# Will this change to a Trainium2 kernel pass its check?

The kernel runs 3 model parts in a row (unet, mamba780, pythia1b) on the 8 cores of one Trainium2 chip. It is written with Tile and Bass and kept as a source tree under src/, which a build step joins into one file. The check builds it, runs it in the instruction-level simulator with the race detector on, and compares the outputs with a reference. The source before the change passes.

## The change

~~~diff
--- a/src/mamba/gate.py
+++ b/src/mamba/gate.py
@@ -1,8 +1,12 @@
 from src.common.kernel import ACT, ALU, BF
 from src.mamba.config import MINE
-def silu(k, c, bank):
+def copy_z(k, c, bank):
     k.act.wait_ge(k.sem("mj.pe"), 9 - c)
-    k.act.activation(k.sb["sz"][:, c], bank[:, 0:MINE], ACT.Silu, scale=k.sb["rst"][:, c : c + 1]).then_inc(k.sem("mg.ac"), 1)
+    k.act.wait_ge(k.sem("mn.pool"), 1)
+    k.act.activation(k.sb["sz"][:, c], bank[:, 0:MINE], ACT.Identity, scale=k.sb["rst"][:, c : c + 1]).then_inc(k.sem("mg.z"), 1)
+def silu(k, c):
+    k.act.wait_ge(k.sem("mg.z"), 3 - c)
+    k.act.activation(k.sb["sz"][:, c], k.sb["sz"][:, c], ACT.Silu).then_inc(k.sem("mg.ac"), 1)
 def gate(k, c, bank):
     s, v, a = k.sb, k.dve, k.act
     v.wait_ge(k.sem("ms.pe"), 10 - 2 * c)
--- a/src/mamba/plan.py
+++ b/src/mamba/plan.py
@@ -25,8 +25,7 @@
     ("dx", (P, 18), F32), ("dl", (P, 18), F32), ("dt", (P, 18), F32), ("da", (P, 18), F32), ("na", (P, 6), F32), ("nrl", (P, 18), F32),
     ("tot", (P, 18), F32), ("er", (P, 18), F32), ("de", (P, 18), F32), ("et", (P, 18), F32), ("ssq", (P, 3), F32),
     ("ssg", (P, 8, 3), F32), ("rs", (P, 3), F32), ("rs24", (24, 1), F32), ("selx", (P, 4, OUT_B), F32)])
-EARLY = UNET_LOADS
-FIRST = EARLY + 1
+FIRST = UNET_LOADS
 L_Z, L_ZX, L_U, L_UX, L_BC, L_BCX, L_DT, L_DTX, L_O = range(FIRST, FIRST + 9)
 LOADS = FIRST + 9
 def _rows(dst, src):
--- a/src/pythia/plan.py
+++ b/src/pythia/plan.py
@@ -1,6 +1,7 @@
 from src.common.arena import pack
 from src.common.kernel import BF, F32, P
-from src.mamba.plan import EARLY, LOADS as MAMBA_LOADS
+from src.mamba.plan import LOADS as MAMBA_LOADS
+from src.unet.plan import EARLY
 from src.pythia.config import CHUNKS, HEAD, NROWS, OWN, TOK, UP
 PLAN = pack("PK", 0, [("kT", (P, 2, TOK, 128), BF), ("pwq", (P, CHUNKS, HEAD), BF), ("pwk", (P, CHUNKS, HEAD), BF), ("pwv", (P, CHUNKS, HEAD), BF),
                       ("vp", (P, TOK, HEAD), BF)])
@@ -17,7 +18,7 @@
 PLAN += pack("MA", 7680, [("rv", (P, 8, 2 * TOK), F32), ("y2row", (TOK, 2048), BF), ("po", (P, CHUNKS, TOK), F32), ("ysl", (P, 2, TOK), F32),
                           ("y2s", (TOK, HEAD), BF), ("lnst", (TOK, 24), F32), ("lnmv", (TOK, 2), F32), ("lnr", (TOK, 1), F32), ("smx", (TOK, 4), F32)])
 L_KP = EARLY
-L_Q, L_K, L_V, L_VP, L_UP0, L_UP1, L_PO, L_DN0, L_DN1 = range(MAMBA_LOADS, MAMBA_LOADS + 9)
+L_K, L_Q, L_V, L_VP, L_UP0, L_UP1, L_PO, L_DN0, L_DN1 = range(MAMBA_LOADS, MAMBA_LOADS + 9)
 def _thirds(dst, src, cuts):
     return [(dst[:, a:b], src[:, a:b]) for a, b in zip(cuts, cuts[1:])]
 def _rows(x):
--- a/src/schedule.py
+++ b/src/schedule.py
@@ -17,39 +17,41 @@
     load.vectors(k)
     k.act.wait_ge(arrival(k, 0, "B"), 16)
     prep.dmas(k)
-    p_prep.dmas(k)
     conv.convolve1(k)
     after_gather(k, 0)
-    stream.issue(k, unet.L_C2, weights[unet.L_C2 : unet.L_KS])
+    stream.issue(k, unet.L_C2, weights[unet.L_C2 : unet.EARLY])
+    stream.issue(k, pythia.L_KP, pythia.early(k))
     conv.block2(k)
     prep.columns(k, k.ps[7])
     prep.diagonals(k)
-    k.pe.wait_ge(k.sem("un.h"), 2)
-    p_prep.columns(k, k.ps[1])
     after_gather(k, 1)
-    stream.issue(k, unet.L_KS, weights[unet.L_KS :])
-    stream.issue(k, pythia.L_KP, pythia.early(k))
+    stream.issue(k, unet.L_KS, weights[unet.EARLY :])
+    inputs = mamba.loads(k)
+    stream.issue(k, mamba.L_Z, inputs[0:2])
     conv.convolve2(k)
     conv.block3(k)
-    k.pe.wait_ge(k.sem("pp.dv"), 1)
-    p_prep.keys(k, (k.ps[0], k.ps[1]))
-    k.pe.wait_ge(k.sem("pk.ac"), 6)
+    p_prep.dmas(k)
     after_gather(k, 2)
-    stream.issue(k, mamba.FIRST, mamba.loads(k))
+    stream.issue(k, mamba.L_U, inputs[2:])
     stream.issue(k, mamba.L_O, mamba.output_loads(k))
+    stream.issue(k, pythia.L_K, pythia.resident(k, "k"))
     attention.run(k)
     conv.send(k, 3, "gB", 256)
     prep.gains(k)
     prep.repeats(k)
+    k.pe.wait_ge(k.sem("un.h"), 8)
+    p_prep.columns(k, k.ps[5])
+    p_prep.keys(k, (k.ps[0], k.ps[1]))
     after_gather(k, 3)
     stream.issue(k, pythia.L_Q, pythia.resident(k, "q"))
     output.project(k)
 def mamba_layer(k, y0):
     b = k.ps
     after_gather(k, 4)
-    stream.issue(k, pythia.L_K, pythia.resident(k, "kvp"))
+    stream.issue(k, pythia.L_V, pythia.resident(k, "vp"))
     stream.issue(k, pythia.L_UP0, pythia.up(k, 0))
     stream.issue(k, pythia.L_UP1, pythia.up(k, 1))
+    k.pe.wait_ge(k.sem("pk.ac"), 6)
     output.turn_rows(k)
     norm.squares(k)
     proj.begin(k)
@@ -66,34 +68,44 @@
     decay.cumulate(k, b[0])
     for x in range(2):
         m_conv.scale(k, x)
-    for g, m in ((0, 1), (1, 2)):
-        decay.fades(k, g, (b[7], b[0])[g % 2])
+    for m in (1, 2):
         proj.channels(k, b[3 + m], 384 + 128 * m)
+    decay.fades(k, 0, b[7])
+    proj.gate(k, b[6], 2, "mn.dv", 2)
+    gate.copy_z(k, 2, b[6])
     for x in (3, 4):
         m_conv.scale(k, x)
-    for g, tiles in ((2, (0, 1)), (3, (2,)), (4, (3, 4))):
-        decay.fades(k, g, (b[7], b[0])[g % 2])
-        for x in tiles:
-            m_conv.taps(k, x)
+    decay.fades(k, 1, b[0])
+    m_conv.taps(k, 0)
+    m_conv.taps(k, 1)
+    proj.gate(k, b[6], 1, "mg.z", 1)
+    decay.fades(k, 2, b[7])
+    gate.copy_z(k, 1, b[6])
+    m_conv.taps(k, 2)
+    decay.fades(k, 3, b[0])
+    proj.gate(k, b[6], 0, "mg.z", 2)
+    gate.copy_z(k, 0, b[6])
+    decay.fades(k, 4, b[7])
+    m_conv.taps(k, 3)
+    m_conv.taps(k, 4)
     load_table(k, SILU)
     for x in range(5):
         m_conv.activate(k, x)
-    proj.gate(k, b[6], 2, "mn.dv", 2)
+    k.pe.wait_ge(k.sem("mf.ac"), 16)
+    m_output.residual24(k, b[0])
+    k.pe.wait_ge(k.sem("mg.z"), 3)
+    m_output.residual(k, b[6])
+    k.sp.wait_ge(k.sem("mo.xp"), 1)
+    k.sp.wait_ge(k.sem("mj.pe"), 9)
+    weights = pythia.last(k)
+    stream.issue(k, pythia.L_PO, weights[0:2])
     ssd.link(k, b[7])
     ssd.turn(k)
-    proj.gate(k, b[1], 1, "mc.ac", 1)
-    m_output.residual24(k, b[0])
-    m_output.residual(k, b[3])
-    weights = pythia.last(k)
     ssd.values(k)
-    proj.gate(k, b[2], 0, "mc.ac", 2)
-    k.sp.wait_ge(k.sem("mo.xp"), 1)
-    k.sp.wait_ge(k.sem("mj.pe"), 9)
-    stream.issue(k, pythia.L_PO, weights[0:2])
-    gate.silu(k, 2, b[6])
+    gate.silu(k, 2)
     ssd.states(k, b[7], b[0])
-    for i, bank in ((1, b[1]), (0, b[2])):
-        gate.silu(k, i, bank)
+    for c in (1, 0):
+        gate.silu(k, c)
     ssd.inside(k, 2, b[4])
     ssd.carried(k, 2, b[7])
     gate.gate(k, 2, b[4])
@@ -102,23 +114,23 @@
     ssd.inside(k, 0, b[3])
     gate.turn(k, 2, b[6])
     ssd.carried_dve(k, 1, b[0])
+    on_rank0_wait(k, "un.rows", got)
     gate.send24(k)
     for c, bank, out in ((1, b[5], b[1]), (0, b[3], b[2])):
         gate.gate(k, c, bank)
         gate.turn(k, c, out)
     k.pe.wait_ge(k.sem("mg.out"), 1)
     m_output.last24(k, b[4])
+    p_prep.gains(k)
+    k.sp.wait_ge(k.sem("un.own"), 16)
     m_output.hand_over(k)
-    p_prep.gains(k)
-    k.pool.wait_ge(k.sem("mo.r"), 32)
-    gate.send(k)
-    k.sp.wait_ge(k.sem("mo.r"), 32)
-    stream.issue(k, pythia.L_DN1, weights[2:])
-    k.sp.wait_ge(k.sem("un.own"), 16)
-    on_rank0_wait(k, "un.rows", got)
 def pythia_layer(k, y1):
     b = k.ps
     load_table(k, EXP)
+    k.pool.wait_ge(k.sem("mo.r"), 32)
+    gate.send(k)
+    k.sp.wait_ge(k.sem("mg.r"), 32)
+    stream.issue(k, pythia.L_DN1, pythia.last(k)[2:])
     p_output.begin(k)
     p_norm.statistics(k)
     p_norm.turn(k, "xh", b[3], "pn.dv", 7)
--- a/src/unet/output.py
+++ b/src/unet/output.py
@@ -5,12 +5,17 @@
 from src.unet.plan import L_O
 def project(k):
     pe, v, s, o, y, g, vec = k.pe, k.dve, k.sb, k.sem("un.o"), k.sem("un.y"), k.sb["gB"], k.sb["vec"]
-    for piece, value in (("A", 32), ("F", 64), ("B", 32)):
-        pe.wait_ge(arrival(k, 3, piece), value)
+    def part(chunks, a, b, first, last):
+        for ch in chunks:
+            mm = pe.matmul(k.ps[2][:, a:b], s["wo"][:, ch, 0:128], g[:, ch, COL + a : COL + b], start=(first and ch == 0), stop=(last and ch == 7), skip_group_check=True)
+        return mm
     pe.wait_ge(ring(k, L_O), TURN * (L_O // RING + 1))
-    for ch in range(CHUNKS):
-        mm = pe.matmul(k.ps[2][:], s["wo"][:, ch, 0:128], g[:, ch, COL : COL + 512], start=(ch == 0), stop=(ch == 9))
-    mm.then_inc(o, 1)
+    pe.wait_ge(arrival(k, 3, "A"), 32)
+    part(range(8), 0, 256, True, False)
+    pe.wait_ge(arrival(k, 3, "F"), 64)
+    part((8, 9), 0, 512, False, False)
+    pe.wait_ge(arrival(k, 3, "B"), 32)
+    part(range(8), 256, 512, False, True).then_inc(o, 1)
     for ch in range(CHUNKS):
         for j in range(4):
             at = COL + 128 * j
--- a/src/unet/plan.py
+++ b/src/unet/plan.py
@@ -53,8 +53,8 @@
     ("ptc", (P, 4, 512), BF, "MA", 12288),
     ("yT", (P, CHUNKS, 384), BF, "YT", 0),
 ]
-L_C1, L_C2, L_Q, L_QS, L_K, L_KS, L_V, L_VS, L_O = 0, 3, 6, 7, 8, 9, 10, 11, 12
-LOADS = 13
+L_C1, L_C2, L_Q, L_QS, L_K, EARLY, L_KS, L_V, L_VS, L_O = 0, 3, 6, 7, 8, 9, 10, 11, 12, 13
+LOADS = 14
 def _rows(dst, src):
     by = src.rearrange("(r q) n -> r q n", q=160)
     return [(dst[:, 0:8], src.rearrange("(r q) n -> q r n", q=160)[0:128])] + [(dst[:, 8 + h], by[:, 128 + h : 160 : 2]) for h in range(2)]
@@ -71,6 +71,6 @@
     last = w["o"].rearrange("(k q) n -> k q n", q=320)[:, 128:192].rearrange("k (x h) n -> k x (h n)", h=2)
     wo = s["wo"]
     out.append([(wo[:, 0:8:2], by[0:128]), (wo[:, 1:8:2], by[192:320]), (wo[:, 8:10].rearrange("p h n -> p (h n)"), last)])
-    assert len(out) == LOADS
+    assert len(out) == LOADS - 1
     return out
 
~~~

## Review

The diff reorders src/schedule.py across the U-Net and Mamba layers, so the order of calls before the change is the base for each hazard. Which calls, banks and waits stand in mamba_layer and around it?

~~~text
$ cat -n src/schedule.py | sed -n '1,80p'
1	from src.common import arena, stream
2	from src.common.exchange import PIECES, arrival, on_rank0_wait, sends_done
3	from src.common.kernel import BF
4	from src.common.tables import EXP, GELU, SILU, load_table
5	from src.mamba import conv as m_conv, decay, gate, norm, output as m_output, plan as mamba, prep, proj, ssd
6	from src.pythia import attention as p_attention, ffn, norm as p_norm, output as p_output, plan as pythia, prep as p_prep, qkv as p_qkv
7	from src.unet import attention, conv, load, output, plan as unet
8	def after_gather(k, n):
9	    k.sp.wait_ge(arrival(k, n, "B"), 16 * (n // 2 + 1))
10	def unet_layer(k):
11	    load.dmas(k)
12	    weights = unet.loads(k)
13	    stream.issue(k, 0, weights[0 : unet.L_C2])
14	    load.turn(k)
15	    prep.columns_begin(k)
16	    conv.block1(k)
17	    load.vectors(k)
18	    k.act.wait_ge(arrival(k, 0, "B"), 16)
19	    prep.dmas(k)
20	    p_prep.dmas(k)
21	    conv.convolve1(k)
22	    after_gather(k, 0)
23	    stream.issue(k, unet.L_C2, weights[unet.L_C2 : unet.L_KS])
24	    conv.block2(k)
25	    prep.columns(k, k.ps[7])
26	    prep.diagonals(k)
27	    k.pe.wait_ge(k.sem("un.h"), 2)
28	    p_prep.columns(k, k.ps[1])
29	    after_gather(k, 1)
30	    stream.issue(k, unet.L_KS, weights[unet.L_KS :])
31	    stream.issue(k, pythia.L_KP, pythia.early(k))
32	    conv.convolve2(k)
33	    conv.block3(k)
34	    k.pe.wait_ge(k.sem("pp.dv"), 1)
35	    p_prep.keys(k, (k.ps[0], k.ps[1]))
36	    k.pe.wait_ge(k.sem("pk.ac"), 6)
37	    after_gather(k, 2)
38	    stream.issue(k, mamba.FIRST, mamba.loads(k))
39	    stream.issue(k, mamba.L_O, mamba.output_loads(k))
40	    attention.run(k)
41	    conv.send(k, 3, "gB", 256)
42	    prep.gains(k)
43	    prep.repeats(k)
44	    after_gather(k, 3)
45	    stream.issue(k, pythia.L_Q, pythia.resident(k, "q"))
46	    output.project(k)
47	def mamba_layer(k, y0):
48	    b = k.ps
49	    after_gather(k, 4)
50	    stream.issue(k, pythia.L_K, pythia.resident(k, "kvp"))
51	    stream.issue(k, pythia.L_UP0, pythia.up(k, 0))
52	    stream.issue(k, pythia.L_UP1, pythia.up(k, 1))
53	    output.turn_rows(k)
54	    norm.squares(k)
55	    proj.begin(k)
56	    got = output.send_rows(k, y0)
57	    proj.dt(k, b[0])
58	    proj.channels(k, b[3], 384)
59	    norm.sums(k, b[7])
60	    for x in range(2):
61	        proj.channels(k, b[1 + x], 768 + 128 * x)
62	    norm.spread(k, b[6])
63	    decay.steps(k, b[0])
64	    m_conv.pad(k)
65	    m_conv.scale(k, 2)
66	    decay.cumulate(k, b[0])
67	    for x in range(2):
68	        m_conv.scale(k, x)
69	    for g, m in ((0, 1), (1, 2)):
70	        decay.fades(k, g, (b[7], b[0])[g % 2])
71	        proj.channels(k, b[3 + m], 384 + 128 * m)
72	    for x in (3, 4):
73	        m_conv.scale(k, x)
74	    for g, tiles in ((2, (0, 1)), (3, (2,)), (4, (3, 4))):
75	        decay.fades(k, g, (b[7], b[0])[g % 2])
76	        for x in tiles:
77	            m_conv.taps(k, x)
78	    load_table(k, SILU)
79	    for x in range(5):
80	        m_conv.activate(k, x)
~~~

Lines 69-77 show that fades alternates between b[7] and b[0] and that channels writes b[3+m]. The diff puts proj.gate into b[6] among these calls and turns the silu order into copy_z. What follows from line 80: which banks are used by ssd, residual and gate, and what waits lie at the tail?

~~~text
$ cat -n src/schedule.py | sed -n '80,159p'
80	        m_conv.activate(k, x)
81	    proj.gate(k, b[6], 2, "mn.dv", 2)
82	    ssd.link(k, b[7])
83	    ssd.turn(k)
84	    proj.gate(k, b[1], 1, "mc.ac", 1)
85	    m_output.residual24(k, b[0])
86	    m_output.residual(k, b[3])
87	    weights = pythia.last(k)
88	    ssd.values(k)
89	    proj.gate(k, b[2], 0, "mc.ac", 2)
90	    k.sp.wait_ge(k.sem("mo.xp"), 1)
91	    k.sp.wait_ge(k.sem("mj.pe"), 9)
92	    stream.issue(k, pythia.L_PO, weights[0:2])
93	    gate.silu(k, 2, b[6])
94	    ssd.states(k, b[7], b[0])
95	    for i, bank in ((1, b[1]), (0, b[2])):
96	        gate.silu(k, i, bank)
97	    ssd.inside(k, 2, b[4])
98	    ssd.carried(k, 2, b[7])
99	    gate.gate(k, 2, b[4])
100	    ssd.inside(k, 1, b[5])
101	    ssd.carried_pe(k, 1, b[0])
102	    ssd.inside(k, 0, b[3])
103	    gate.turn(k, 2, b[6])
104	    ssd.carried_dve(k, 1, b[0])
105	    gate.send24(k)
106	    for c, bank, out in ((1, b[5], b[1]), (0, b[3], b[2])):
107	        gate.gate(k, c, bank)
108	        gate.turn(k, c, out)
109	    k.pe.wait_ge(k.sem("mg.out"), 1)
110	    m_output.last24(k, b[4])
111	    m_output.hand_over(k)
112	    p_prep.gains(k)
113	    k.pool.wait_ge(k.sem("mo.r"), 32)
114	    gate.send(k)
115	    k.sp.wait_ge(k.sem("mo.r"), 32)
116	    stream.issue(k, pythia.L_DN1, weights[2:])
117	    k.sp.wait_ge(k.sem("un.own"), 16)
118	    on_rank0_wait(k, "un.rows", got)
119	def pythia_layer(k, y1):
120	    b = k.ps
121	    load_table(k, EXP)
122	    p_output.begin(k)
123	    p_norm.statistics(k)
124	    p_norm.turn(k, "xh", b[3], "pn.dv", 7)
125	    p_norm.affine(k, 0, "ha", b[3])
126	    p_norm.affine(k, 1, "hm", b[3])
127	    for i, bank in enumerate((b[1], b[2], b[6])):
128	        p_qkv.project(k, i, bank)
129	    p_qkv.finish(k, (b[1], b[2], b[6]), b[0])
130	    p_attention.scores(k, b[4], b[5])
131	    p_attention.softmax(k, b[5])
132	    ffn.up(k, b[7], range(0, 4))
133	    p_attention.turn(k, b[0], b[3])
134	    p_attention.mix(k, b[1])
135	    ffn.up(k, b[7], range(4, 8))
136	    load_table(k, GELU)
137	    ffn.gelu(k, b[7])
138	    p_norm.turn(k, "xrow", b[4], "mo.r", 32)
139	    p_norm.residual(k, b[4])
140	    p_output.partial(k, b[6])
141	    for c in (2, 1, 0):
142	        m_output.block_scale(k, c)
143	    p_output.send(k, b[6])
144	    p_output.reduce_dve(k)
145	    m_output.project(k, 2, b[4])
146	    m_output.project(k, 1, b[5])
147	    p_output.rows(k, b[2])
148	    m_output.project(k, 0, b[3])
149	    for c, bank in ((2, b[4]), (1, b[5]), (0, b[3])):
150	        m_output.evacuate(k, c, bank)
151	    got = m_output.rows(k, y1)
152	    on_rank0_wait(k, "mo.rows", got)
153	    k.sp.wait_ge(k.sem("mo.own"), 32)
154	def store(k, i, rows):
155	    with k.tc.If(k.rank(k.sp) == 0):
156	        k.nc.sync.dma_start(out=k.outs[i], in_=rows[:, :])
157	def run(k):
158	    arena.place(k, unet.PLAN)
159	    arena.place(k, mamba.PLAN)
~~~

The schedule lines cover the order of calls. The diff names mo.xp, residual and residual24, now moved before ssd.link with residual in b[6] in place of b[3]. Which waits guard the bank of residual24 and of residual, and which semaphore counts does src/mamba/output.py hold?

~~~text
$ cat -n src/mamba/output.py | sed -n '1,75p'
1	from src.common.exchange import to_rank0
2	from src.common.kernel import ALU, AXIS, BF
3	from src.common.stream import RING, TURN, ring
4	from src.mamba.config import EPS, INNER, OUT, OUT_A, OUT_B
5	from src.mamba.plan import L_O
6	PICK = (0, 1, 8, 9)
7	def residual(k, bank):
8	    s, pe = k.sb, k.pe
9	    for c in range(3):
10	        for i, ch in enumerate(PICK):
11	            mm = pe.matmul(bank[:, OUT_B * c : OUT_B * c + OUT_B], s["yT"][:, ch, 128 * c : 128 * c + 128], s["sel"][:, i], start=(i == 0), stop=(i == 3))
12	    mm.then_inc(k.sem("mo.xp"), 1)
13	    k.dve.wait_ge(k.sem("mo.xp"), 1)
14	    k.dve.tensor_copy(s["xb"][:].rearrange("p c n -> p (c n)"), bank[:, 0 : 3 * OUT_B]).then_inc(k.sem("mo.x"), 1)
15	def residual24(k, bank):
16	    s, pe, b, eye = k.sb, k.pe, bank[:].bitcast(BF), k.sb["eye_bf"]
17	    pe.transpose(b[0:24, 0:128], s["x0"][:, 360:384], eye[:])
18	    pe.transpose(b[0:24, 128:160], s["x1"][64:96, 104:128], eye[64:96, 64:96])
19	    for i, ch in enumerate(PICK):
20	        mm = pe.matmul(bank[0:24, 128 : 128 + OUT_B], s["yT"][:, ch, 360:384], s["sel"][:, i], start=(i == 0), stop=(i == 3))
21	    mm.then_inc(k.sem("mo.pe24"), 1)
22	    v = k.dve
23	    v.wait_ge(k.sem("mo.pe24"), 1)
24	    v.tensor_copy(s["x24"][:, 0:OUT_A], b[0:24, 0:OUT_A])
25	    v.tensor_copy(s["x24"][:, OUT_A:OUT], bank[0:24, 128 : 128 + OUT_B]).then_inc(k.sem("mo.dv24"), 1)
26	def scale(k, out, sums, dv, value, pool):
27	    v = k.dve
28	    v.tensor_reduce(out, sums, AXIS.X, ALU.add).then_inc(dv, 1)
29	    v.wait_ge(dv, value - 1)
30	    v.tensor_scalar(out, out, 1.0 / INNER, EPS, ALU.mult, ALU.add).then_inc(dv, 1)
31	    k.pool.wait_ge(dv, value)
32	    k.pool.tensor_tensor(out, out, k.sb["neghalf"][0 : out.shape[0], 0:1], ALU.pow).then_inc(pool, 1)
33	def last24(k, bank):
34	    s, pe, v = k.sb, k.pe, k.dve
35	    pe.wait_ge(ring(k, L_O), TURN * (L_O // RING + 1))
36	    pe.wait_ge(k.sem("mg.r24"), 32)
37	    for kk in range(24):
38	        mm = pe.matmul(bank[0:24, 0:OUT], s["G24"][:, kk], s["wom"][:, kk], start=(kk == 0), stop=(kk == 23))
39	    mm.then_inc(k.sem("mo.pe24"), 1)
40	    v.wait_ge(k.sem("mg.r24"), 32)
41	    scale(k, s["rs24"][:], s["ssg24"][:], k.sem("mo.dv24"), 3, k.sem("mo.pool24"))
42	    v.wait_ge(k.sem("mo.pool24"), 1)
43	    v.wait_ge(k.sem("mo.pe24"), 2)
44	    v.scalar_tensor_tensor(s["y24"][:], bank[0:24, 0:OUT], s["rs24"][:], s["x24"][:], ALU.mult, ALU.add).then_inc(k.sem("mo.dv24"), 1)
45	def hand_over(k):
46	    p, x, y = k.pool, k.sb["xrow"], k.sb["y24"]
47	    p.wait_ge(k.sem("mo.dv24"), 4)
48	    how = dict(remote_sem=k.sem("mo.r"), local_sem=k.sem("mg.l"), repeat="R p c -> S p (R c)")
49	    p.remote_dma_broadcast_einops(x[:, 0 : 8 * OUT_A], y[:, 0:OUT_A], **how)
50	    p.remote_dma_broadcast_einops(x[:, 8 * OUT_A :], y[:, OUT_A:OUT], **how)
51	def block_scale(k, c):
52	    k.dve.wait_ge(k.sem("mg.r"), 32)
53	    scale(k, k.sb["rs"][:, c : c + 1], k.sb["ssg"][:, :, c], k.sem("mo.dv"), 6 - 2 * c, k.sem("mo.pool"))
54	def project(k, c, bank):
55	    s, pe = k.sb, k.pe
56	    pe.wait_ge(k.sem("mg.r"), 32)
57	    for kk in range(24):
58	        mm = pe.matmul(bank[:, 0:OUT], s["G"][:, kk, 128 * c : 128 * c + 128], s["wom"][:, kk], start=(kk == 0), stop=(kk == 23))
59	    mm.then_inc(k.sem("mo.pe"), 1)
60	def evacuate(k, c, bank):
61	    s, v, n = k.sb, k.dve, 3 - c
62	    rs = s["rs"][:, c : c + 1]
63	    v.wait_ge(k.sem("mo.x"), 1)
64	    v.wait_ge(k.sem("mo.pool"), n)
65	    v.wait_ge(k.sem("mo.pe"), n)
66	    v.scalar_tensor_tensor(s["y1a"][:, c], bank[:, 0:OUT_A], rs, s["xt"][:, c], ALU.mult, ALU.add)
67	    v.scalar_tensor_tensor(s["y1b"][:, c], bank[:, OUT_A:OUT], rs, s["xb"][:, c], ALU.mult, ALU.add).then_inc(k.sem("mo.y"), 1)
68	def rows(k, dram):
69	    a, b = k.sb["y1a"][:], k.sb["y1b"][:]
70	    out = dram.rearrange("(i p) c -> p i c", p=128)
71	    first = 8 * OUT_A
72	    def moves(r):
73	        return [(out[:, :, OUT_A * r : OUT_A * r + OUT_A], a), (out[:, :, first + OUT_B * r : first + OUT_B * r + OUT_B], b)]
74	    k.pool.wait_ge(k.sem("mo.y"), 3)
75	    k.sp.wait_ge(k.sem("mo.y"), 3)
~~~

The schedule lines give the old order: residual24 in b[0] after the second proj.gate. Lines 17-20 of src/mamba/output.py hold no wait of their own, so the diff's new wait on mf.ac 16 must free b[0]. Which instructions of src/mamba/decay.py use b[0] and b[7], and which increments does mf.ac get by group?

~~~text
$ cat -n src/mamba/decay.py | sed -n '1,75p'
1	from src.common.kernel import ACT, ALU
2	def blocks(ap):
3	    return ap.rearrange("p (c h) -> p c h", c=3)
4	def steps(k, bank):
5	    s, v, a, dv, ac = k.sb, k.dve, k.act, k.sem("md.dv"), k.sem("md.ac")
6	    a.wait_ge(k.sem("mp.dv"), 5)
7	    a.activation(s["na"][:], s["b18"][:, 6:12], ACT.Exp).then_inc(ac, 1)
8	    v.wait_ge(k.sem("mj.pe"), 1)
9	    v.wait_ge(k.sem("mn.pool"), 1)
10	    v.tensor_tensor(blocks(s["dx"][:]), blocks(bank[:, 0:18]), s["rst"][:].unsqueeze(2).to_broadcast([128, 3, 6]), ALU.mult).then_inc(dv, 1)
11	    v.wait_ge(dv, 1)
12	    v.tensor_tensor(blocks(s["dx"][:]), blocks(s["dx"][:]), s["b18"][:, 0:6].unsqueeze(1).to_broadcast([128, 3, 6]), ALU.add).then_inc(dv, 1)
13	    a.wait_ge(dv, 2)
14	    a.activation(s["dl"][:], s["dx"][:], ACT.Abs).then_inc(ac, 1)
15	    a.wait_ge(ac, 2)
16	    a.activation(s["dl"][:], s["dl"][:], ACT.Exp, scale=-1.0).then_inc(ac, 1)
17	    a.wait_ge(ac, 3)
18	    a.activation(s["dl"][:], s["dl"][:], ACT.Ln, bias=1.0).then_inc(ac, 1)
19	    v.wait_ge(ac, 4)
20	    v.scalar_tensor_tensor(s["dt"][:], s["dx"][:], 0.0, s["dl"][:], ALU.max, ALU.add).then_inc(dv, 1)
21	    v.wait_ge(dv, 3)
22	    na = s["na"][:].unsqueeze(1).to_broadcast([128, 3, 6])
23	    v.scalar_tensor_tensor(blocks(s["da"][:]), blocks(s["dt"][:]), -1.0, na, ALU.mult, ALU.mult).then_inc(dv, 1)
24	    v.wait_ge(dv, 4)
25	    v.tensor_copy(s["dah"][:], s["da"][:]).then_inc(dv, 1)
26	    v.wait_ge(dv, 5)
27	    v.tensor_tensor(s["dal"][:], s["da"][:], s["dah"][:], ALU.subtract).then_inc(dv, 1)
28	def cumulate(k, bank):
29	    s, pe, v, a, dv, ac = k.sb, k.pe, k.dve, k.act, k.sem("md.dv"), k.sem("md.ac")
30	    pe.wait_ge(dv, 4)
31	    pe.matmul(bank[:, 0:18], s["tri"][:], s["da"][:])
32	    pe.matmul(bank[:, 18:36], s["ones_f"][:], s["da"][:]).then_inc(k.sem("md.pe"), 1)
33	    v.wait_ge(k.sem("md.pe"), 1)
34	    v.tensor_scalar(s["nrl"][:], bank[:, 0:18], -1.0, None, ALU.mult).then_inc(dv, 1)
35	    v.tensor_copy(s["tot"][:], bank[:, 18:36]).then_inc(dv, 1)
36	    v.wait_ge(dv, 8)
37	    v.tensor_tensor(s["de"][:], s["tot"][:], s["nrl"][:], ALU.add).then_inc(dv, 1)
38	    a.wait_ge(dv, 9)
39	    a.activation(s["er"][:], s["nrl"][:], ACT.Exp, scale=-1.0).then_inc(ac, 1)
40	    a.activation(s["de"][:], s["de"][:], ACT.Exp).then_inc(ac, 1)
41	    a.activation(s["et"][:], s["tot"][:], ACT.Exp).then_inc(ac, 1)
42	def fades(k, g, bank):
43	    s, pe, a, fp, fa = k.sb, k.pe, k.act, k.sem("mf.pe"), k.sem("mf.ac")
44	    n = 4 if g < 4 else 2
45	    if g == 0:
46	        pe.wait_ge(k.sem("md.dv"), 9)
47	    elif g >= 2:
48	        pe.wait_ge(fa, 4 * (g - 1))
49	    pe.matmul(bank[:, 0 : 128 * n], s["eye_bf"][:], s["mask4"][:, 0 : 128 * n], start=True, stop=False)
50	    for i in range(n):
51	        q = 4 * g + i
52	        for term in ("dah", "dal"):
53	            mm = pe.matmul(bank[:, 128 * i : 128 * i + 128], s[term][:, q : q + 1].to_broadcast([128, 128]), s["tri_bf"][:], start=False,
54	                           stop=(i == n - 1 and term == "dal"))
55	    mm.then_inc(fp, 1)
56	    a.wait_ge(fp, g + 1)
57	    for i in range(n):
58	        q = 4 * g + i
59	        a.activation(s["E"][:, q], bank[:, 128 * i : 128 * i + 128], ACT.Exp, bias=s["nrl"][:, q : q + 1]).then_inc(fa, 1)
~~~

The diff moves proj.gate in among the fades calls of src/mamba/decay.py, with mn.dv 2, mg.z 1 and mg.z 2 as its waits. Which waits and increments stand in src/mamba/proj.py, and what value of mj.pe belongs to each gate?

~~~text
$ cat -n src/mamba/proj.py | sed -n '1,60p'
1	from src.common.exchange import arrival
2	from src.mamba.config import CHUNKS, DT, MINE, WIDTH, Z
3	from src.mamba.norm import GATHER
4	def begin(k):
5	    for piece, value in (("A", 48), ("F", 96), ("B", 48)):
6	        k.pe.wait_ge(arrival(k, GATHER, piece), value)
7	    k.pe.wait_ge(k.sem("mp.w"), 14)
8	    k.pe.wait_ge(k.sem("un.y"), 4)
9	def dt(k, bank):
10	    s, pe = k.sb, k.pe
11	    for i in range(3):
12	        for ch in range(CHUNKS):
13	            mm = pe.matmul(bank[:, 6 * i : 6 * i + 6], s["yT"][:, ch, 128 * i : 128 * i + 128], s["win"][:, ch, DT:WIDTH], start=(ch == 0), stop=(ch == 9))
14	    mm.then_inc(k.sem("mj.pe"), 1)
15	def channels(k, bank, first):
16	    for ch in range(CHUNKS):
17	        mm = k.pe.matmul(bank[:, 0:384], k.sb["win"][:, ch, first : first + 128], k.sb["yT"][:, ch], start=(ch == 0), stop=(ch == 9))
18	    mm.then_inc(k.sem("mj.pe"), 1)
19	def gate(k, bank, i, sem, value):
20	    k.pe.wait_ge(k.sem(sem), value)
21	    for ch in range(CHUNKS):
22	        mm = k.pe.matmul(bank[:, 0:384], k.sb["yT"][:, ch, 128 * i : 128 * i + 128], k.sb["win"][:, ch, Z : Z + MINE], start=(ch == 0), stop=(ch == 9))
23	    mm.then_inc(k.sem("mj.pe"), 1)
~~~

The diff leaves ssd.link in b[7] but moves residual24 and residual ahead of link and turn, and the gates no longer wait for mc.ac 1 and 2; the first of these two waits preceded both residuals on the PE. Which waits, banks and counts does src/mamba/ssd.py hold in link, turn, values, states and inside?

~~~text
$ cat -n src/mamba/ssd.py | sed -n '1,80p'
1	from src.common.kernel import ALU, BF
2	from src.mamba.config import HEAD, HEADS, MINE
3	def heads(ap):
4	    return ap.rearrange("p (h e) -> p h e", h=HEADS)
5	def over(col, c, n):
6	    return col[:, HEADS * c : HEADS * c + HEADS].unsqueeze(2).to_broadcast([128, HEADS, n])
7	def link(k, bank):
8	    s, pe, a, v = k.sb, k.pe, k.act, k.dve
9	    pe.wait_ge(k.sem("mc.ac"), 2)
10	    for c in range(3):
11	        t = slice(128 * c, 128 * c + 128)
12	        mm = pe.matmul(bank[:, t], s["putT"][:, t], s["getT"][:, t])
13	    mm.then_inc(k.sem("ms.pe"), 1)
14	    a.wait_ge(k.sem("ms.pe"), 1)
15	    a.copy(s["link"][:], bank[:, 0:384]).then_inc(k.sem("ms.ac"), 1)
16	    v.wait_ge(k.sem("ms.ac"), 1)
17	    for c in range(3):
18	        v.wait_ge(k.sem("mf.ac"), 6 * c + 6)
19	        e = s["E"][:, 6 * c : 6 * c + 6]
20	        v.tensor_tensor(e, e, s["link"][:, 128 * c : 128 * c + 128].unsqueeze(1).to_broadcast([128, HEADS, 128]), ALU.mult).then_inc(k.sem("ms.dv"), 1)
21	def turn(k):
22	    s, pe, sp = k.sb, k.pe, k.sem("ms.pe")
23	    b4, b5, eye = k.ps[4][:].bitcast(BF), k.ps[5][:].bitcast(BF), s["eye_bf"]
24	    pe.wait_ge(k.sem("mc.ac"), 5)
25	    for c in range(3):
26	        for m in range(3):
27	            dst = (b4[:, 512 * c : 512 * c + 384] if c < 2 else b5[:, 0:384])[:, 128 * m : 128 * m + 128]
28	            mm = pe.transpose(dst, s["valT"][:, m, 128 * c : 128 * c + 128], eye[:])
29	        if c == 1:
30	            mm.then_inc(sp, 1)
31	    for c in range(2):
32	        mm = pe.transpose(b5[:, 512 + 128 * c : 640 + 128 * c], s["putT"][:, 128 * c : 128 * c + 128], eye[:])
33	    mm.then_inc(sp, 1)
34	def values(k):
35	    s, v, a, sp, dv = k.sb, k.dve, k.act, k.sem("ms.pe"), k.sem("ms.dv")
36	    b4, b5 = k.ps[4][:].bitcast(BF), k.ps[5][:].bitcast(BF)
37	    a.wait_ge(sp, 3)
38	    a.copy(s["put2"][:].rearrange("p c n -> p (c n)"), b5[:, 512:768]).then_inc(k.sem("ms.ac"), 1)
39	    v.wait_ge(sp, 2)
40	    for c in range(2):
41	        v.tensor_tensor(heads(s["vald"][:, c]), heads(b4[:, 512 * c : 512 * c + 384]), over(s["dt"], c, HEAD), ALU.mult).then_inc(dv, 1)
42	    v.wait_ge(k.sem("md.ac"), 7)
43	    for c in range(2):
44	        v.wait_ge(dv, 4 + c)
45	        v.tensor_tensor(heads(s["vald2"][:, c]), heads(s["vald"][:, c]), over(s["de"], c, HEAD), ALU.mult).then_inc(dv, 1)
46	    v.wait_ge(k.sem("ms.ac"), 2)
47	    v.tensor_tensor(heads(s["vald"][:, 2]), heads(b5[:, 0:384]), over(s["dt"], 2, HEAD), ALU.mult).then_inc(dv, 1)
48	def states(k, bank1, bank2):
49	    s, pe, v, sp, dv = k.sb, k.pe, k.dve, k.sem("ms.pe"), k.sem("ms.dv")
50	    pe.wait_ge(dv, 7)
51	    pe.wait_ge(k.sem("ms.ac"), 2)
52	    for c, bank in enumerate((bank1, bank2)):
53	        pe.matmul(bank[:, 0:MINE], s["put2"][:, c], s["vald2"][:, c]).then_inc(sp, 1)
54	    v.wait_ge(sp, 4)
55	    v.tensor_copy(s["S1"][:], bank1[:, 0:MINE]).then_inc(dv, 1)
56	    v.tensor_tensor(heads(s["Rb"][:]), heads(bank1[:, 0:MINE]), over(s["et"], 1, HEAD), ALU.mult).then_inc(dv, 1)
57	    v.wait_ge(sp, 5)
58	    v.wait_ge(dv, 10)
59	    v.tensor_tensor(s["S2"][:], s["Rb"][:], bank2[:, 0:MINE], ALU.add).then_inc(dv, 1)
60	def inside(k, c, bank):
61	    s, pe = k.sb, k.pe
62	    pe.wait_ge(k.sem("ms.dv"), 8)
63	    for m in range(3):
64	        pe.matmul(bank[:, 128 * m : 128 * m + 128], s["valT"][:, m, 128 * c : 128 * c + 128], s["dskip"][:, m], start=(m == 0), stop=False, skip_group_check=True)
65	    for h in range(HEADS):
66	        mm = pe.matmul(bank[:, HEAD * h : HEAD * h + HEAD], s["E"][:, 6 * c + h], s["vald"][:, c, HEAD * h : HEAD * h + HEAD],
67	                       start=False, stop=(h == HEADS - 1), skip_group_check=True)
68	    mm.then_inc(k.sem("ms.pe"), 1)
69	def carried_pe(k, c, bank):
70	    k.pe.wait_ge(k.sem("ms.dv"), 11)
71	    k.pe.matmul(bank[:, 0:MINE], k.sb["getT"][:, 128 * c : 128 * c + 128], k.sb["S2" if c == 2 else "S1"][:]).then_inc(k.sem("ms.pe"), 1)
72	def carried_dve(k, c, bank):
73	    k.dve.wait_ge(k.sem("ms.pe"), 11 - 2 * c)
74	    k.dve.tensor_tensor(heads(k.sb["ysum"][:, c - 1]), heads(bank[:, 0:MINE]), over(k.sb["er"], c, HEAD), ALU.mult).then_inc(k.sem("ms.dv"), 1)
75	def carried(k, c, bank):
76	    carried_pe(k, c, bank)
77	    carried_dve(k, c, bank)
~~~

fades sums to 4*4+2 = 18 on mf.ac, so 16 frees b[0] after group 3. turn waits mc.ac 5, and residual used to follow it on the PE, whereas SP waits mo.xp before loading PO. Where do src/mamba/plan.py's sz, x24, xb and conv tiles lie?

~~~text
$ cat -n src/mamba/plan.py | sed -n '1,75p'
1	from concourse import bass
2	from src.common.arena import pack
3	from src.common.kernel import BF, F32, P
4	from src.mamba.config import BC, CHUNKS, DT, EXTRA, MINE, OUT, OUT_A, OUT_B, U, WIDTH, Z
5	from src.unet.plan import LOADS as UNET_LOADS
6	KC = CHUNKS + EXTRA
7	PLAN = pack("CONST", 4096, [("tri", (P, 128), F32), ("ones_f", (P, 128), F32), ("mask4", (P, 512), BF), ("mask_f", (P, 512), F32)])
8	PLAN += pack("MW", 0, [("win", (P, KC, WIDTH), BF)])
9	PLAN += pack("CONST", 1632, [("tri_bf", (P, 128), BF), ("dah", (P, 18), BF), ("dal", (P, 18), BF), ("gT24", (P, 3, 24), BF)])
10	PLAN += pack("MO", 0, [("wom", (P, 24, OUT), BF)])
11	PLAN += pack("UG", 0, [("G", (P, 24, 384), BF)])
12	PLAN += pack("UA", 6400, [
13	    ("E", (P, 18, 128), BF), ("vald", (P, 3, MINE), BF), ("vald2", (P, 2, MINE), BF), ("S1", (P, MINE), BF), ("S2", (P, MINE), BF),
14	    ("ysum", (P, 2, MINE), F32)])
15	PLAN += pack("UA", 19456, [("wcol", (P, 10), BF), ("sel", (P, 4, OUT_B), BF)])
16	PLAN += pack("UG", 18432, [
17	    ("link", (P, 384), BF), ("put2", (P, 2, 128), BF), ("y1a", (P, 3, OUT_A), BF), ("y1b", (P, 3, OUT_B), BF), ("xb", (P, 3, OUT_B), BF),
18	    ("G24", (P, 24, 24), BF), ("ssg24", (24, 8), F32), ("y24", (24, OUT), BF), ("x24", (24, OUT), BF)])
19	PLAN += pack("MA", 0, [("sq", (P, CHUNKS, 384), BF)])
20	PLAN += pack("MA", 0, [("sz", (P, 3, MINE), BF), ("mg", (P, 3, MINE), BF), ("gT", (P, 3, 384), BF), ("sqj", (P, MINE), BF)])
21	PLAN += pack("MA", 7680, [("Rb", (P, 384), F32), ("uS", (P, 5, 392), BF), ("valT", (P, 3, 384), BF), ("putT", (P, 384), BF), ("getT", (P, 384), BF)])
22	PLAN += pack("MA", 16992, [
23	    ("dg", (P, 20, 128), BF), ("dskip", (P, 3, 128), BF), ("mvrow", (17, 128), BF), ("trow", (4, 640), BF), ("brow3", (1, 18), BF),
24	    ("gcol", (P, 17), F32), ("tapc", (P, 20), F32), ("b18", (P, 18), F32), ("skc", (P, 3), F32), ("rst", (P, 3), F32),
25	    ("dx", (P, 18), F32), ("dl", (P, 18), F32), ("dt", (P, 18), F32), ("da", (P, 18), F32), ("na", (P, 6), F32), ("nrl", (P, 18), F32),
26	    ("tot", (P, 18), F32), ("er", (P, 18), F32), ("de", (P, 18), F32), ("et", (P, 18), F32), ("ssq", (P, 3), F32),
27	    ("ssg", (P, 8, 3), F32), ("rs", (P, 3), F32), ("rs24", (24, 1), F32), ("selx", (P, 4, OUT_B), F32)])
28	EARLY = UNET_LOADS
29	FIRST = EARLY + 1
30	L_Z, L_ZX, L_U, L_UX, L_BC, L_BCX, L_DT, L_DTX, L_O = range(FIRST, FIRST + 9)
31	LOADS = FIRST + 9
32	def _rows(dst, src):
33	    by = src.rearrange("(r q) n -> r q n", q=160)
34	    return [(dst[:, 0:8], src.rearrange("(r q) n -> q r n", q=160)[0:128])] + [(dst[:, 8 + h], by[:, 128 + h : 160 : 2]) for h in range(2)]
35	def _extra(dst, src):
36	    last = src[1408:1440].rearrange("(c h) n -> c h n", h=2)
37	    return [(dst[:, 10], src[1280:1408]), (dst[0:96, 11], src[1440:1536]), (dst[0:16, 12:14], last)]
38	def loads(k):
39	    win, w = k.sb["win"], {x: k.ins[f"mamba780_w_{x}"] for x in ("z", "u", "dt")}
40	    mine = w["u"][:, bass.ds(k.rank(k.sp) * MINE, MINE)]
41	    out = []
42	    for at, n, src in ((Z, MINE, w["z"]), (U, MINE, mine), (BC, 256, w["u"][:, 3072:3328]), (DT, 6, w["dt"])):
43	        out += [_rows(win[:, :, at : at + n], src[0:1280]), _extra(win[:, :, at : at + n], src)]
44	    return out
45	def output_loads(k):
46	    w, rank = k.sb["wom"], k.rank(k.sp)
47	    by = k.ins["mamba780_w_o"].rearrange("(k p) n -> p k n", p=128)
48	    a, b = by[:, :, bass.ds(rank * OUT_A, OUT_A)], by[:, :, bass.ds(rank * OUT_B + 1280, OUT_B)]
49	    return [[(w[:, 0:12, 0:OUT_A], a[:, 0:12]), (w[:, 12:24, 0:OUT_A], a[:, 12:24]), (w[:, :, OUT_A:OUT], b)]]
50	def vectors(k):
51	    s, ins = k.sb, {x: k.ins[f"mamba780_{x}"] for x in ("g_a", "taps", "dt_bias", "a_log", "skip", "g_o")}
52	    g, r = ins["g_a"], s["mvrow"]
53	    by = g[0:1280].rearrange("(r q) -> r q", q=160)
54	    out = [(r[0:8, :], by[:, 0:128], False)]
55	    out += [(r[8 + h : 9 + h, :].rearrange("o (r c) -> o r c", r=8), by[:, 128 + h : 160 : 2].unsqueeze(0), True) for h in range(2)]
56	    out += [(r[10:11, :], g[1280:1408].unsqueeze(0), False), (r[11:12, 0:96], g[1440:1536].unsqueeze(0), False)]
57	    out += [(r[12 + h : 13 + h, 0:16], g[1408 + h : 1440 : 2].unsqueeze(0), True) for h in range(2)]
58	    out += [(r[14:17, :], ins["g_o"].rearrange("(m p) -> m p", p=128), False)]
59	    mine = ins["taps"][:, bass.ds(k.rank(k.act) * MINE, MINE)]
60	    out += [(s["trow"][:, 0:384], mine, False), (s["trow"][:, 384:640], ins["taps"][:, 3072:3328], False)]
61	    return out + [(s["brow3"][:, 6 * i : 6 * i + 6], ins[x].unsqueeze(0), False) for i, x in enumerate(("dt_bias", "a_log", "skip"))]
~~~

Hazards named: PO and the next load may overwrite conv or SSD tiles now that mo.xp comes earlier; sz is written earlier; KP moves to load 9 and K before Q; the key preparation moves behind attention. Where does src/pythia/plan.py place these tiles, and which loads make weights[0:2]?

~~~text
$ cat -n src/pythia/plan.py | sed -n '1,75p'
1	from src.common.arena import pack
2	from src.common.kernel import BF, F32, P
3	from src.mamba.plan import EARLY, LOADS as MAMBA_LOADS
4	from src.pythia.config import CHUNKS, HEAD, NROWS, OWN, TOK, UP
5	PLAN = pack("PK", 0, [("kT", (P, 2, TOK, 128), BF), ("pwq", (P, CHUNKS, HEAD), BF), ("pwk", (P, CHUNKS, HEAD), BF), ("pwv", (P, CHUNKS, HEAD), BF),
6	                      ("vp", (P, TOK, HEAD), BF)])
7	PLAN += pack("MA", 0, [("kp", (P, TOK, HEAD), BF)])
8	PLAN += pack("UW", 0, [("wup", (P, CHUNKS, 128 * UP), BF)])
9	PLAN += [("wdown", (P, UP, 2048), BF, "MW", 0), ("pwo", (P, 2, 2048), BF, "MW", 32768)]
10	PLAN += pack("SPARE", 4352, [("prow", (NROWS, 128), BF), ("pcol", (P, NROWS), F32), ("rot", (64, 64), BF)])
11	PLAN += pack("UA", 2560, [("xrow", (TOK, 128 * OWN), BF)])
12	PLAN += pack("UA", 6400, [
13	    ("xh", (TOK, 128 * OWN), BF), ("xT", (P, CHUNKS, TOK), BF), ("ha", (P, CHUNKS, TOK), BF), ("hm", (P, CHUNKS, TOK), BF), ("pgain", (P, 4, CHUNKS, TOK), BF),
14	    ("pt1", (P, CHUNKS, TOK), BF), ("qk", (P, 2, 2, TOK), BF), ("vT", (P, 2, TOK), F32), ("prod", (P, 2, TOK), F32), ("sS", (P, TOK), F32),
15	    ("pe1", (TOK, 130), BF), ("pT", (P, TOK), BF), ("dg2", (TOK, 2, TOK), F32), ("rp", (P, 2, TOK), F32), ("mixT", (P, 2, TOK), BF),
16	    ("upb", (P, UP, TOK), F32), ("hid", (P, UP, TOK), BF), ("eye8", (P, 128), BF)])
17	PLAN += pack("MA", 7680, [("rv", (P, 8, 2 * TOK), F32), ("y2row", (TOK, 2048), BF), ("po", (P, CHUNKS, TOK), F32), ("ysl", (P, 2, TOK), F32),
18	                          ("y2s", (TOK, HEAD), BF), ("lnst", (TOK, 24), F32), ("lnmv", (TOK, 2), F32), ("lnr", (TOK, 1), F32), ("smx", (TOK, 4), F32)])
19	L_KP = EARLY
20	L_Q, L_K, L_V, L_VP, L_UP0, L_UP1, L_PO, L_DN0, L_DN1 = range(MAMBA_LOADS, MAMBA_LOADS + 9)
21	def _thirds(dst, src, cuts):
22	    return [(dst[:, a:b], src[:, a:b]) for a, b in zip(cuts, cuts[1:])]
23	def _rows(x):
24	    return x.rearrange("(k p) n -> p k n", p=128)
25	def early(k):
26	    past = k.ins["pythia1b_k_past"].rearrange("b o s e -> s (b o) e")
27	    return [_thirds(k.sb["kp"], past, (0, 8, 16, 24))]
28	def resident(k, names):
29	    past = k.ins["pythia1b_v_past"].rearrange("b o s e -> s (b o) e")
30	    return [_thirds(k.sb["vp"], past, (0, 8, 16, 24)) if x == "p" else _thirds(k.sb[f"pw{x}"], _rows(k.ins[f"pythia1b_w_{x}"]), (0, 6, 11, 16)) for x in names]
31	def up(k, half):
32	    cuts = (0, 3, 6, 8) if half == 0 else (8, 11, 14, 16)
33	    return [_thirds(k.sb["wup"], _rows(k.ins["pythia1b_w_up"]), cuts)]
34	def last(k):
35	    o, dn = _rows(k.ins["pythia1b_w_o"]), _rows(k.ins["pythia1b_w_down"])
36	    w = k.sb["pwo"]
37	    out = [[(w[:, 0], o[:, 0]), (w[:, 1, 0:1024], o[:, 1, 0:1024]), (w[:, 1, 1024:2048], o[:, 1, 1024:2048])]]
38	    return out + [_thirds(k.sb["wdown"], dn, cuts) for cuts in ((0, 2, 3, 4), (4, 6, 7, 8))]
~~~

The diff renumbers src/unet/plan.py to leave slot 9 for EARLY, and output.project now accumulates in ps[2] with start set in columns 0 to 255 alone. Which tiles of the U-Net lie in the arenas shared with the earlier K, Z and KP loads?

~~~text
$ cat -n src/unet/plan.py | sed -n '1,76p'
1	from concourse import bass
2	from src.common.kernel import BF, F32, P
3	from src.unet.config import CHUNKS, MINE, PITCH
4	PLAN = [
5	    ("eye", (P, 128), F32, "CONST", 0),
6	    ("groups", (P, 512), BF, "CONST", 512),
7	    ("groups_f", (P, 512), F32, "UA", 14944),
8	    ("eye_bf", (P, 128), BF, "CONST", 2560),
9	    ("ones_bf", (P, 128), BF, "CONST", 2816),
10	    ("wc1", (P, CHUNKS, 3, MINE), BF, "UW", 0),
11	    ("wc2", (P, CHUNKS, 3, MINE), BF, "UW", 9600),
12	    ("wq", (P, CHUNKS, 192), BF, "UW", 19200),
13	    ("wk", (P, CHUNKS, 192), BF, "UW", 23040),
14	    ("wv", (P, CHUNKS, MINE), BF, "UW", 26880),
15	    ("wo", (P, CHUNKS, MINE), BF, "UW", 30080),
16	    ("gA", (P, CHUNKS, PITCH), BF, "UG", 0),
17	    ("gB", (P, CHUNKS, PITCH), BF, "UG", 11520),
18	    ("xt", (P, 4, MINE), BF, "UA", 0),
19	    ("x0", (P, 512), BF, "UA", 1280),
20	    ("x1", (P, 128), BF, "UA", 2304),
21	    ("xn0", (P, 512), F32, "UA", 2560),
22	    ("xn1", (P, 128), F32, "UA", 4608),
23	    ("h0", (P, 512), BF, "UA", 5120),
24	    ("h1", (P, 128), BF, "UA", 6144),
25	    ("vrow", (16, MINE), BF, "UA", 6400),
26	    ("vrow4", (16, 128), BF, "UA", 6720),
27	    ("vec", (P, 11, 2), F32, "UA", 6976),
28	    ("gn_st", (P, 12), F32, "UA", 7072),
29	    ("gn_mv", (P, 4), F32, "UA", 7136),
30	    ("gn_gm", (P, 4), F32, "UA", 7168),
31	    ("gn_hi", (P, 4), BF, "CONST", 1536),
32	    ("gn_lo", (P, 4), BF, "CONST", 1568),
33	    ("gn_ms", (P, 2), F32, "CONST", 1600),
34	    ("gn_sc", (P, 2), F32, "UA", 7200),
35	    ("gn_bi", (P, 2), F32, "UA", 7232),
36	    ("brow", (4, 128), BF, "UA", 7264),
37	    ("brv", (1, MINE), BF, "UA", 7520),
38	    ("bcol", (P, 4), F32, "UA", 7840),
39	    ("bvb", (P, MINE), F32, "UA", 7872),
40	    ("q0", (P, 512), BF, "UA", 8512),
41	    ("k0", (P, 512), BF, "UA", 9536),
42	    ("qs", (P, 256), BF, "UA", 10560),
43	    ("ks", (P, 512), BF, "UA", 11072),
44	    ("v0", (P, 4, MINE), BF, "UA", 12096),
45	    ("negm", (P, 3, 4), BF, "UA", 13376),
46	    ("mrow", (P, 512), BF, "UA", 13408),
47	    ("mrowc", (P, 256), BF, "UA", 14432),
48	    ("rec0", (P, 512), F32, "UA", 14944),
49	    ("rec1", (P, 128), F32, "UA", 16992),
50	    ("inv64", (P, 128), BF, "CONST", 3072),
51	    ("neghalf", (P, 128), F32, "CONST", 3456),
52	    ("pt", (P, 2, 4, 512), BF, "UG", 0),
53	    ("ptc", (P, 4, 512), BF, "MA", 12288),
54	    ("yT", (P, CHUNKS, 384), BF, "YT", 0),
55	]
56	L_C1, L_C2, L_Q, L_QS, L_K, L_KS, L_V, L_VS, L_O = 0, 3, 6, 7, 8, 9, 10, 11, 12
57	LOADS = 13
58	def _rows(dst, src):
59	    by = src.rearrange("(r q) n -> r q n", q=160)
60	    return [(dst[:, 0:8], src.rearrange("(r q) n -> q r n", q=160)[0:128])] + [(dst[:, 8 + h], by[:, 128 + h : 160 : 2]) for h in range(2)]
61	def loads(k):
62	    s, w = k.sb, {x: k.ins[f"unet_w_{x}"] for x in ("c1", "c2", "q", "k", "v", "o")}
63	    odd = k.rank(k.sp) % 2
64	    out = [_rows(s[f"w{c}"][:, :, j], w[c][j]) for c in ("c1", "c2") for j in range(3)]
65	    for x in "qk":
66	        out.append(_rows(s[f"w{x}"][:, :, 0:128], w[x][:, bass.ds(odd * 192, 128)]))
67	        out.append(_rows(s[f"w{x}"][:, :, 128:192], w[x][:, 128:192]))
68	    out.append(_rows(s["wv"][:, :, 0:128], w["v"][:, bass.ds(odd * 192, 128)]))
69	    out.append(_rows(s["wv"][:, :, 128:160], w["v"][:, bass.ds(odd * 32 + 128, 32)]))
70	    by = w["o"].rearrange("(k q) n -> q k n", q=320)
71	    last = w["o"].rearrange("(k q) n -> k q n", q=320)[:, 128:192].rearrange("k (x h) n -> k x (h n)", h=2)
72	    wo = s["wo"]
73	    out.append([(wo[:, 0:8:2], by[0:128]), (wo[:, 1:8:2], by[192:320]), (wo[:, 8:10].rearrange("p h n -> p (h n)"), last)])
74	    assert len(out) == LOADS
75	    return out
~~~

The plans printed the tiles: the packs of pgain and E both start at UA 6400, kp lies in MA from 0 under sq, pwo in MW at 32768. The diff moves p_prep.gains ahead of hand_over, and columns and keys behind attention. Which engine writes pgain, and behind which wait?

~~~text
$ cat -n src/pythia/prep.py | sed -n '1,70p'
1	from src.common.kernel import ACT, ALU, BF
2	from src.common.stream import RING, TURN, ring
3	from src.pythia.config import CHUNKS, COS, NROWS, ROT, ROWS, SCALE, SIN, TOK
4	from src.pythia.plan import L_KP
5	NVEC = len(ROWS) + 4
6	def dmas(k):
7	    s, ld, ins = k.sb, k.sem("pp.ld"), k.ins
8	    at = 0
9	    for name, n in ROWS:
10	        k.act.dma_start(out=s["prow"][at : at + n, :], in_=ins[f"pythia1b_{name}"].rearrange("(k p) -> k p", p=128)).then_inc(ld, 16)
11	        at += n
12	    for row, name in ((COS, "cos"), (SIN, "sin")):
13	        for half in (0, ROT):
14	            k.act.dma_start(out=s["prow"][row : row + 1, half : half + ROT], in_=ins[f"pythia1b_{name}"]).then_inc(ld, 16)
15	def columns(k, bank):
16	    s, pe, v, dv = k.sb, k.pe, k.dve, k.sem("pp.dv")
17	    b, eye, rot = bank[:].bitcast(BF), s["eye"], s["rot"]
18	    pe.wait_ge(k.sem("pp.ld"), 16 * NVEC)
19	    pe.transpose(b[:, 0:NROWS], s["prow"][:], s["eye_bf"][0:NROWS, 0:NROWS]).then_inc(k.sem("pp.pe"), 1)
20	    v.wait_ge(k.sem("pp.pe"), 1)
21	    v.tensor_copy(s["pcol"][:], b[:, 0:NROWS]).then_inc(dv, 1)
22	    cos, sin = s["pcol"][:, COS : COS + 1], s["pcol"][:, SIN : SIN + 1]
23	    v.wait_ge(dv, 1)
24	    v.tensor_scalar(sin[32:64], sin[32:64], -1.0, None, ALU.mult).then_inc(dv, 1)
25	    v.tensor_scalar(rot[:], eye[0:64, 0:64], cos[0:64], None, ALU.mult).then_inc(dv, 1)
26	    v.wait_ge(dv, 3)
27	    v.scalar_tensor_tensor(rot[:, 0:32], eye[0:64, 32:64], sin[0:64], rot[:, 0:32], ALU.mult, ALU.add).then_inc(dv, 1)
28	    v.scalar_tensor_tensor(rot[:, 32:64], eye[0:64, 0:32], sin[0:64], rot[:, 32:64], ALU.mult, ALU.add).then_inc(dv, 1)
29	def keys(k, banks):
30	    s, pe, a, kp, ka = k.sb, k.pe, k.act, k.sem("pk.pe"), k.sem("pk.ac")
31	    pe.wait_ge(ring(k, L_KP), TURN * (L_KP // RING + 1))
32	    for g in range(6):
33	        m, b0, bank = g // 3, 8 * (g % 3), banks[g % 2][:].bitcast(BF)
34	        if g >= 2:
35	            pe.wait_ge(ka, g - 1)
36	        for i in range(8):
37	            mm = pe.transpose(bank[:, 128 * i : 128 * i + 128], s["kp"][:, b0 + i, 128 * m : 128 * m + 128], s["eye_bf"][:])
38	        mm.then_inc(kp, 1)
39	        a.wait_ge(kp, g + 1)
40	        a.activation(s["kT"][:, m, b0 : b0 + 8].rearrange("p b s -> p (b s)"), bank, ACT.Copy, scale=SCALE).then_inc(ka, 1)
41	def gains(k):
42	    for i in range(4):
43	        src = k.sb["pcol"][:, CHUNKS * i : CHUNKS * i + CHUNKS].unsqueeze(2).to_broadcast([128, CHUNKS, TOK])
44	        k.dve.tensor_copy(k.sb["pgain"][:, i], src).then_inc(k.sem("pg.dv"), 1)
~~~

The plans name the arenas MW, MA, PK, UW, UG, YT and SPARE but print no bases. The diff now loads Z after gather 1, kp after gather 0 and pwk after gather 2, and PO after mo.xp. Where do the arenas start, and which of the streamed loads carry a wait?

~~~text
$ grep -rnE '"(MW|MA|PK|UW|UG|UA|YT|MO|SPARE|CONST)"|RING|TURN|wait_ge' src/common
src/common/stream.py:1:RING = 8
src/common/stream.py:2:TURN = 48
src/common/stream.py:4:    return k.sem(f"w{i % RING}")
src/common/stream.py:8:        if i >= RING:
src/common/stream.py:9:            k.sp.wait_ge(ring(k, i), TURN * (i // RING))
src/common/exchange.py:35:            k.pool.wait_ge(k.sem(sem), value)
src/common/exchange.py:42:            k.pool.wait_ge(k.sem("p2p"), transfers * get_cc_xor_peer_info(arm.logical, r).peer_dma_mask.bit_count())
src/common/groupnorm.py:10:    v.wait_ge(dv, at + 1)
src/common/groupnorm.py:12:    v.wait_ge(dv, at + 2)
src/common/groupnorm.py:14:    v.wait_ge(dv, at + 3)
src/common/groupnorm.py:16:    v.wait_ge(dv, at + 4)
src/common/groupnorm.py:18:    v.wait_ge(dv, at + 5)
src/common/groupnorm.py:20:    k.pe.wait_ge(dv, at + 6)
src/common/groupnorm.py:33:    v.wait_ge(k.sem("gn.pe"), n + 1)
src/common/groupnorm.py:35:    v.wait_ge(dv, at + 1)
src/common/groupnorm.py:37:    v.wait_ge(dv, at + 2)
src/common/groupnorm.py:39:    k.pool.wait_ge(dv, at + 3)
src/common/groupnorm.py:42:    v.wait_ge(k.sem("gn.pool"), n + 1)
src/common/groupnorm.py:44:    v.wait_ge(dv, at + 5)
~~~

Line 44 of src/pythia/prep.py shows that the DVE writes pgain, so it stays behind last24's mo.pe24 2. src/common printed no arena base. Open are the arena bases, the bank readers before the moved channels, columns and keys, and the taps' engine. Which src lines place arenas, name ps banks or use un.h, mn.dv and mc.ac?

~~~text
$ grep -rnE '\b(MW|YT)\b"? ?[:=]|"(MW|YT)", [^03]|[^_]ps\[[0-9a-z]|sem\("(un\.h|mn\.dv|mc\.ac|mc\.pe)"' src
src/mamba/norm.py:16:    s, pe, v, tp, dv = k.sb, k.pe, k.dve, k.sem("mn.pe"), k.sem("mn.dv")
src/mamba/norm.py:34:    k.dve.tensor_copy(s["Rb"][:], bank[:, 0:384]).then_inc(k.sem("mn.dv"), 1)
src/mamba/conv.py:9:    v.wait_ge(k.sem("mn.dv"), 2)
src/mamba/conv.py:11:    v.tensor_tensor(k.sb["uS"][:, x, LEFT : LEFT + 384], k.ps[1 + x][:, 0:384], k.sb["Rb"][:], ALU.mult).then_inc(k.sem("mc.dv"), 1)
src/mamba/conv.py:17:        mm = pe.matmul(k.ps[1 + x][:, 0:384], s["dg"][:, 4 * TAPS[x] + j], s["uS"][:, x, at : at + 384], start=(j == 0), stop=(j == 3))
src/mamba/conv.py:18:    mm.then_inc(k.sem("mc.pe"), 1)
src/mamba/conv.py:22:    a.wait_ge(k.sem("mc.pe"), 1 + x)
src/mamba/conv.py:23:    a.activation(out, k.ps[1 + x][:, 0:384], ACT.Silu).then_inc(k.sem("mc.ac"), 1)
src/mamba/ssd.py:9:    pe.wait_ge(k.sem("mc.ac"), 2)
src/mamba/ssd.py:23:    b4, b5, eye = k.ps[4][:].bitcast(BF), k.ps[5][:].bitcast(BF), s["eye_bf"]
src/mamba/ssd.py:24:    pe.wait_ge(k.sem("mc.ac"), 5)
src/mamba/ssd.py:36:    b4, b5 = k.ps[4][:].bitcast(BF), k.ps[5][:].bitcast(BF)
src/schedule.py:25:    prep.columns(k, k.ps[7])
src/schedule.py:27:    k.pe.wait_ge(k.sem("un.h"), 2)
src/schedule.py:28:    p_prep.columns(k, k.ps[1])
src/schedule.py:35:    p_prep.keys(k, (k.ps[0], k.ps[1]))
src/common/arena.py:4:SIZES = dict(CONST=8192, UW=33280, UG=23040, UA=19968, MO=9216, PK=49152, MA=27648, MW=28928, YT=7680, SPARE=5600)
src/common/arena.py:25:        k.ps[i] = k.nc.alloc_psum_tensor(f"bank{i}", [P, 512], F32)
src/common/arena.py:32:        tiles = [t[:] for t in (*(k.sb[n] for n in sorted(k.sb.touched)), *(k.ps[i] for i in sorted(k.ps.touched)), *dram)]
src/common/groupnorm.py:21:    bank = k.ps[6]
src/common/groupnorm.py:34:    v.tensor_scalar(gm[:], k.ps[6][:, 0:4], 1.0 / SIZE, None, ALU.mult).then_inc(dv, 1)
src/unet/output.py:12:        mm = pe.matmul(k.ps[2][:], s["wo"][:, ch, 0:128], g[:, ch, COL : COL + 512], start=(ch == 0), stop=(ch == 9))
src/unet/output.py:17:            mm = pe.matmul(k.ps[3][32 * j : 32 * j + 32, 0:128], s["wo"][:, ch, 128:160], g[:, ch, at : at + 128],
src/unet/output.py:21:    v.scalar_tensor_tensor(s["x0"][:], k.ps[2][:], vec[:, BO, 0:1], s["xn0"][:], ALU.add, ALU.add).then_inc(y, 1)
src/unet/output.py:23:    v.scalar_tensor_tensor(s["x1"][:], k.ps[3][:, 0:128], vec[:, BO, 1:2], s["xn1"][:], ALU.add, ALU.add).then_inc(y, 1)
src/unet/output.py:28:    bank, eye = k.ps[0][:].bitcast(BF), s["eye_bf"]
src/unet/conv.py:32:    s, a, h = k.sb, k.act, k.sem("un.h")
src/unet/conv.py:40:    k.pool.wait_ge(k.sem("un.h"), 2 * n + 2)
src/unet/conv.py:44:    wide, fold = k.ps[0][:].bitcast(BF)[:, 0:512], k.ps[1][:].bitcast(BF)[:, 0:128]
src/unet/conv.py:55:    convolve(k, 0, k.sb["wc1"], L_C1, k.sb["gA"], k.ps[4], k.ps[5])
src/unet/conv.py:58:    wide, fold = k.ps[4][:], k.ps[5][:, 0:128]
src/unet/conv.py:67:    convolve(k, 1, k.sb["wc2"], L_C2, k.sb["gB"], k.ps[2], k.ps[3])
src/unet/conv.py:70:    v.wait_ge(k.sem("un.h"), 2)
src/unet/conv.py:71:    for a, (out, bank, x) in enumerate((("xn0", k.ps[2][:], "x0"), ("xn1", k.ps[3][:, 0:128], "x1"))):
src/unet/attention.py:9:    lo, hi = (k.ps[b] for b in RING[t % 2])
src/unet/attention.py:28:        v.tensor_reduce(k.sb["negm"][:, head, col : col + 1], k.ps[bank][:], AXIS.X, ALU.max, negate=True).then_inc(k.sem("un.mx"), 1)
src/unet/attention.py:55:        mm = scores_t(k, k.ps[b], slice(0, 512), 64 * i, s["k0"][:, r], s["q0"][:], s["mrow"][:])
src/unet/attention.py:59:        a.copy(s["mrowc"][:], k.ps[6][:, 0:256]).then_inc(ex, 1)
src/unet/attention.py:62:        a.activation(s["pt"][:, i, rt], k.ps[b][:], ACT.Exp).then_inc(ex, 1)
src/unet/attention.py:83:            mm = k.pe.matmul(k.ps[bank][64 * head : 64 * head + 64, :], val, k.sb["pt"][:, head, rt], start=(rt == 0), stop=(rt == 3),
(61 lines in all)
~~~

The grep answered three points: SIZES stands in src/common/arena.py:4, the taps run on the PE in ps[1+x], and Rb's copy increments mn.dv. It did not show what pieces A and B cover, nor all of attention's bank readers; 61 lines matched and not all were printed.

## Verdict

1. The change moves loads and key preparation, computes Z earlier in b[6], and moves both residuals before link.
2. residual24 in b[0]: mc.ac waits used to precede it. Fades 0 to 3 give mf.ac 16, and group 3 is the last in b[0]; closed. link in b[7] keeps mc.ac 2, which ACT increments after group 4; closed.
3. b[6]: gate 2 waits for mn.dv 2, the next gates for mg.z 1 and 2, residual for mg.z 3. mj.pe is 1+5 before them, so 7, 8, 9 match copy_z; no cycle found. The taps use ps[1] to ps[5].
4. DN0 overlaps win, and PO likely YT. SP waits for mj.pe 9 and mo.xp; residual follows every moved gate and residual24 on the PE. The conv tiles lie in MA, so they need no mc.ac wait.
5. pgain, in a pack that starts at UA 6400 like E's: the DVE writes it after last24's mo.pe24 2; closed.
6. ps[2]: columns 256 to 511 get no start of their own. ssd.inside starts a bank with 128 columns in the same way in the passing source, so likely sound.
7. kp takes slot 9: its wait value stays 96, on ring semaphore w1 in place of w5. The printed plans put no U-Net tile in MW, PK or MA 0 to 12287.
8. Open: the columns covered by A and B, and attention's readers of ps[0], ps[1] and ps[5], likely behind un.h 8. The heaviest risk is the piece split; it is weighed as likely correct.

Forecast: passes.

## The check

~~~text
tile_stack_unet_mamba780_pythia1b.py: 34 modules, 1697 lines
Relative error of output 0 in the simulator: 2.764e-03
Relative error of output 1 in the simulator: 4.613e-03
Relative error of output 2 in the simulator: 5.408e-03
1 passed
~~~

## What the pass rests on

The check printed "1 passed", with relative errors of 2.764e-03 to 5.408e-03, so it confirms the verdict but does not say why. The earlier residual24 needs b[0] free of group 3, and fades 4 waits for mf.ac 12 alone. Does the kernel fail when the PE wait for mf.ac 16 is taken away?

The wait for mf.ac 16 holds the PE until ACT has read all four blocks of group 3 from b[0]. residual24 then overwrites that bank. Before the change, the mc.ac waits of link, turn and gate stood between. Without the new wait the PE is held at fades 4 by mf.ac 12 and at gate 0 by mg.z 2, and both can be met before group 3 is read. The transposes then likely write b[0] while ACT reads it for E, with nothing to order the two accesses.

~~~diff
--- a/src/schedule.py
+++ b/src/schedule.py
@@ -91,7 +91,6 @@
     load_table(k, SILU)
     for x in range(5):
         m_conv.activate(k, x)
-    k.pe.wait_ge(k.sem("mf.ac"), 16)
     m_output.residual24(k, b[0])
     k.pe.wait_ge(k.sem("mg.z"), 3)
     m_output.residual(k, b[6])
~~~

Data race: the race detector likely raises RaceCondition on bank0, between a PE write of residual24 and an ACT activation of fades group 3. The build should pass and no deadlock should occur.

~~~text
tile_stack_unet_mamba780_pythia1b.py: 34 modules, 1696 lines
E   concourse.bass_interp.WorkerRaceCondition: Worker process crashed during simulation: 1 (exit code 1), 2 (exit code 1), 3 (exit code 1), 4 (exit code 1), 5 (exit code 1), 6 (exit code 1), 7 (exit code 1), 8 (exit code 1)
E   Worker 1 raised bass_rust.PsumBankConflict: PSUM bank conflict (core 0): PE WRITE(bank0) and the earlier Activation READ(bank0) both use PSUM bank 0, partitions 0-31, and nothing orders them: the earlier instruction is Activation instruction #113 and engine PE is only synchronized with Activation instructions through #109. Two engines may not access one 2048-byte PSUM bank within the same 32-partition quadrant at the same time, reads included and whether or not their bytes overlap (here partitions 0-127 on Activation and 0-23 on PE): the bank is one single-ported RAM per partition and the hardware does not arbitrate. On trn2 the NEFF runs to completion and NRT reports TRAINIUM_NC_ERROR_TYPE_PSUM_COLLISION (NRT_EXEC_COMPLETED_WITH_ERR, code 1004), a colliding read can return corrupted data and a colliding Activation or DVE write is mostly dropped; measured for every pairing of a PE write, an Activation read or write and a DVE read or write in one block, clean across quadrants and across banks. Order the two with a semaphore wait, or put them on different banks. (neuron-cc's schedu
E   Prior Instruction I-2134 : ACT Activation out=[dt.bfloat16@timed_kernel/E_155_set+1920:[[2304, 128], [1, 128]]] in=[dt.float32@bank0_set+384:[[512, 128], [1, 128]], dt.float32@timed_kernel/nrl_197_set+15:[[18, 128], [1, 1]], 1, 0] func=ActivationFunctionType.Exp  update:S[mf_ac]++1 layer=timed_kernel
E   Current Instruction I-2179 :  PE Matmult out=[dt.bfloat16@bank0_set:[[1024, 24], [1, 128]]] in=[dt.bfloat16@timed_kernel/eye_bf_97_set:[[128, 128], [1, 128]], dt.bfloat16@timed_kernel/x0_108_set+360:[[512, 128], [1, 24]]] start_tensor_calc=True stop_tensor_calc=True is_transpose=True tile_size=(128, 32) tile_position=(0, 0)  layer=timed_kernel
E   Prior READ AP: PhysicalAccessPattern(ap=[[512, 128], [1, 128]], offset=384, dtype=dt.float32, dynamic_ap_info=None, memref='bank0', memsetref='bank0_set', shape_register=None, bass_ap=None)
E   Current WRITE AP: PhysicalAccessPattern(ap=[[1024, 24], [1, 128]], offset=0, dtype=dt.bfloat16, dynamic_ap_info=None, memref='bank0', memsetref='bank0_set', shape_register=None, bass_ap=None)
E   Prior Instruction Traceback:
E     File "test_sim_stack_unet_mamba780_pythia1b.py", line 1161, in test_tile_stack_unet_mamba780_pythia1b
E       _rtest()
E     File "test_sim_stack_unet_mamba780_pythia1b.py", line 867, in test_tile_stack_unet_mamba780_pythia1b
E       _ret = tile_stack_unet_mamba780_pythia1b_kernel(tc, ins, outs)
E     File "src/main.py:9, in tile_stack_unet_mamba780_pythia1b_kernel
E       schedule__run(common_kernel__Kernel(tc, ins, outs))
E     File "src/schedule.py:178, in schedule__run
E       schedule__mamba_layer(k, y0)
E     File "src/schedule.py:85, in schedule__mamba_layer
E       mamba_decay__fades(k, 3, b[0])
E     File "src/mamba/decay.py:59, in mamba_decay__fades
E       a.activation(s["E"][:, q], bank[:, 128 * i : 128 * i + 128], common_kernel__ACT.Exp, bias=s["nrl"][:, q : q + 1]).then_inc(fa, 1)
E   Current Instruction Traceback:
E     File "test_sim_stack_unet_mamba780_pythia1b.py", line 1161, in test_tile_stack_unet_mamba780_pythia1b
E       _rtest()
E     File "test_sim_stack_unet_mamba780_pythia1b.py", line 867, in test_tile_stack_unet_mamba780_pythia1b
E       _ret = tile_stack_unet_mamba780_pythia1b_kernel(tc, ins, outs)
E     File "src/main.py:9, in tile_stack_unet_mamba780_pythia1b_kernel
E       schedule__run(common_kernel__Kernel(tc, ins, outs))
E     File "src/schedule.py:178, in schedule__run
E       schedule__mamba_layer(k, y0)
E     File "src/schedule.py:94, in schedule__mamba_layer
E       mamba_output__residual24(k, b[0])
E     File "src/mamba/output.py:17, in mamba_output__residual24
E       pe.transpose(b[0:24, 0:128], s["x0"][:, 360:384], eye[:])
E   (The other workers' errors are in this exception's `raised`, and on stderr.)
1 failed
~~~

## Why

The change moves residual24 ahead of link and turn in src/schedule.py, and the gates drop their mc.ac waits, so no PE wait for mc.ac precedes its writes to b[0] any more. The new PE wait for mf.ac 16 stands in: groups 0 to 3 of fades in src/mamba/decay.py add four each, and ACT reads group 3 from b[0]. With that wait removed, the check reported PsumBankConflict on bank0 between an ACT read of group 3 and residual24's first transpose. The runs do not isolate the other moves.

In these versions, residual24's write to b[0] held when a PE wait stood before it for an ACT count reached after group 3's reads (mc.ac before the change, mf.ac 16 after it), and failed once the wait for mf.ac 16 was removed.

Read before the verdict: src/schedule.py:1-80, src/schedule.py:80-159, src/mamba/output.py:1-75, src/mamba/decay.py:1-75, src/mamba/proj.py:1-60, src/mamba/ssd.py:1-80, src/mamba/plan.py:1-75, src/pythia/plan.py:1-75, src/unet/plan.py:1-76, src/pythia/prep.py:1-70.
